# Will this change to a Trainium2 kernel pass its check?

The kernel runs 3 model parts in a row (aimv2, helium, llama1b) on the 8 cores of one Trainium2 chip. It is written with Tile and Bass and kept as a source tree under src/, which a build step joins into one file. The check builds it, runs it in the instruction-level simulator with the race detector on, and compares the outputs with a reference. The source before the change passes.

## The change

~~~diff
--- a/src/helium/loads.py
+++ b/src/helium/loads.py
@@ -11,9 +11,13 @@
 def load_angles(k, b):
     loads = [(raw, raw[:], k.ins[name][:, :].rearrange("(t p) c -> p t c", p=P)) for raw, name in ((b.cosn, "helium_cos"), (b.sinn, "helium_sin"))]
     k.stream.load("load_angles", loads)
+def load_queries(k, b, after):
+    k.stream.load("load_helium_q", rows(k, b, 0)[:1], after=after)
 def load_front(k, b, after):
     low, high = rows(k, b, 0), rows(k, b, 1)
-    k.stream.load("load_helium", [low[1], low[0], low[2], high[1], high[0], high[2]], after=after)
+    k.stream.load("load_helium", [low[1], high[0], low[2]], after=after)
+def load_upper(k, b, after):
+    k.stream.load("load_helium_up", rows(k, b, 1)[1:], after=after)
 def load_back(k, b, after):
     src = k.ins["helium_w_o"][:, :].rearrange("(k p) c -> p k c", p=P)
     k.stream.load("load_helium_o", pieces(b.wo, b.wo[:], src, 8), after=after)
--- a/src/llama1b/loads.py
+++ b/src/llama1b/loads.py
@@ -1,5 +1,5 @@
 from src.common.stream import pieces
-from src.common.types import CORES, P
+from src.common.types import P
 from src.llama1b.config import SEQS
 def load_cache(k, c, which, halves, after):
     src = k.ins[{"k": "llama1b_k_past", "v": "llama1b_v_past"}[which]][:, 0, :, :].rearrange("b (p t) e -> p b t e", p=P)
@@ -8,15 +8,11 @@
     k.stream.load("load_cache", [both[i] for i in halves], after=after)
 def pairs(ap):
     return ap.rearrange("(r p j) c -> p r (j c)", p=P, j=2)
-def queries(k, c, half):
-    r = slice(half * CORES // 2, (half + 1) * CORES // 2)
-    return c.wq, c.wq[:].rearrange("p (r j) c -> p r (j c)", j=2)[:, r, :], pairs(k.ins["llama1b_w_q"][:, :])[:, r, :]
 def load_queries(k, c, after):
-    k.stream.load("load_llama1b", [queries(k, c, 0)], after=after)
+    k.stream.load("load_llama1b", [(c.wq, c.wq[:].rearrange("p (r j) c -> p r (j c)", j=2), pairs(k.ins["llama1b_w_q"][:, :]))], after=after)
 def load_front(k, c, after):
     ins = k.ins
-    loads = [queries(k, c, 1)]
-    loads += [(c.wkv, c.wkv[:, :, i, :, :].rearrange("p r j c -> p r (j c)"), pairs(ins[f"llama1b_w_{name}"][:, :])) for i, name in enumerate("kv")]
+    loads = [(c.wkv, c.wkv[:, :, i, :, :].rearrange("p r j c -> p r (j c)"), pairs(ins[f"llama1b_w_{name}"][:, :])) for i, name in enumerate("kv")]
     for raw, name in ((c.cosn, "cos"), (c.sinn, "sin")):
         loads.append((raw, raw[:], ins[f"llama1b_{name}"][0:1, :].to_broadcast([P, 32])))
     k.stream.load("load_llama1b", loads, after=after)
--- a/src/schedule.py
+++ b/src/schedule.py
@@ -69,19 +69,19 @@
         (scores, a, 1), (a_qkv.products_v, a, (6, 7)), (scores, a, 2), (scores, a, 3), (exponents, a, 1), (values, a),
         (queries, a, 0, 1), (scores, a, 0), (exponents, a, 2),
         (warm, 4, 2), (divide, a, 1), (weights, a, 1), (exponents, a, 3), (warm, 5, 2), (copy, a, 1, dve), (mix, a, 1), (send_mix, a, 1),
+        (h_loads.load_queries, b, [a.mixs[1]]),
         (divide, a, 2), (weights, a, 2), (warm, 6, 1), (copy, a, 2, act), (exponents, a, 0), (mix, a, 2), (send_mix, a, 2),
-        (divide, a, 3), (weights, a, 3), (warm, 5, 2), (copy, a, 3, dve), (mix, a, 3), (send_mix, a, 3),
+        (divide, a, 3), (weights, a, 3), (warm, 5, 2), (copy, a, 3, dve), (mix, a, 3),
         (gains.turn, 4, 2), (divide, a, 0), gain(dve, a.wg, range(1)), (warm, 4, 1),
-        (project, a, 1), (send_x1, a, 1), (weights, a, 0), (copy, a, 0, act), gain(dve, a.wg, range(1, 5)), (warm, 4, 2), (mix, a, 0),
-        (project, a, 2), (send_x1, a, 2), gain(dve, a.wg, range(5, 8)), gain(act, a.wu, range(2)),
-        (project, a, 3), (send_x1, a, 3), (send_mix, a, 0), (h_loads.load_front, b, [a.x1s[3]]), gain(act, a.wu, range(2, 4)), (warm, 4, 6),
+        (project, a, 1), (send_x1, a, 1), (send_mix, a, 3), (weights, a, 0), (copy, a, 0, act), gain(dve, a.wg, range(1, 5)), (warm, 4, 2), (mix, a, 0),
+        (project, a, 2), (send_x1, a, 2), (h_loads.load_front, b, [a.x1s[2]]), gain(dve, a.wg, range(5, 8)), gain(act, a.wu, range(4)), (warm, 4, 6),
         (sq, a, 1, dve), gain(dve, a.wu, range(4, 8)),
         (up, a, 1, 0, range(4)), (sums, a, 1), (roots, a, 1), (up, a, 1, 0, range(4, 8)), (halve, a, 1), (activate, a, 1), (up, a, 1, 1), (multiply, a, 1),
-        (turn, a, 1), (down, a, 1, dve, act), (send_down, a, 1),
+        (turn, a, 1), (down, a, 1, dve, act), (send_down, a, 1), (h_loads.load_upper, b, [a.dns[1]]), (project, a, 3), (send_x1, a, 3), (send_mix, a, 0),
         (sq, a, 2, dve), (up, a, 2, 0), (h_weights.twice, b), (sums, a, 2), (roots, a, 2), scale(dve, 0, range(3)), (halve, a, 2), (activate, a, 2),
         (up, a, 2, 1), (sq, a, 3, act), scale(dve, 0, (3, 4)), (multiply, a, 2), (h_weights.angles, b, (4, 5)), (warm, 2, 3), (turn, a, 2),
         scale(act, 1, range(4)), (project, a, 0), scale(dve, 0, (5, 6, 7)), (warm, 2, 1),
-        (a_fold.run, a, 1), (a_fold.send, a, 1), scale(dve, 1, (5, 6, 7)), (down, a, 2, act, act),
+        (a_fold.run, a, 1), (a_fold.send, a, 1), (h_loads.load_back, b, [a.ys[1]]), (l_loads.load_queries, c, [a.ys[1]]), scale(dve, 1, (5, 6, 7)), (down, a, 2, act, act),
         (send_down, a, 2), scale(act, 1, (4,)), (h_weights.add_up, b, range(4)), (up, a, 3, 0), (sums, a, 3), (roots, a, 3),
         (h_weights.add_up, b, (5, 6, 7, 4)), (halve, a, 3), (activate, a, 3), (up, a, 3, 1), (send_x1, a, 0), (multiply, a, 3), (warm, 7, 1),
     ]
@@ -93,7 +93,7 @@
     swap, values, table, rotate, own = h_qkv.swap, h_qkv.values, h_norm.table, h_qkv.rotate, h_project.own_columns
     mix = lambda t, h: [(h_att.mix, b, t, h), (h_att.send, b, t, h)]
     return [
-        (sq, a, b, 0, act), (h_loads.load_back, b, [a.zR[0]]), (l_loads.load_queries, c, [a.zR[0]]),
+        (sq, a, b, 0, act),
         (products, a, b, 0, 0), (rounded, b, 0, 0), (sums, b, 0), (roots, b, 0), (products, a, b, 0, 1), (swap, b, 0, 0),
         (products, a, b, 0, 2), (rounded, b, 0, 1), (rotate, b, 0, 0), (swap, b, 0, 1), (values, b, 0), (spread, b, 0), (table, b, 0), (rotate, b, 0, 1), (own, a, b, 0),
         (warm, 4, 3),
@@ -101,20 +101,21 @@
         (divide, b, 0, 0), (divide, b, 0, 1), (weights, b, 0, 0, dve), (weights, b, 0, 1, act), (warm, 5, 1), *mix(0, 0), *mix(0, 1), (send_z, a, 2), (turn, a, 3),
         (down, a, 3, dve, act), (a_up.squares, a, 0, act), (up, a, 0, 0), (a_up.sums, a, 0), (a_up.roots, a, 0), (a_up.halve, a, 0), (a_up.activate, a, 0),
         (up, a, 0, 1), (send_down, a, 3), (a_up.multiply, a, 0), (a_fold.all_rows, a, 1, act, 3),
-        (h_project.run, b, 0), (l_loads.load_front, c, [b.mixb[0]]),
-        (sq, a, b, 1, dve), (l_enter.pick, b, c), (l_enter.send, c), (products, a, b, 1, 0), (rounded, b, 1, 0), (sums, b, 1), (roots, b, 1),
+        (h_project.run, b, 0),
+        (sq, a, b, 1, dve), (l_enter.pick, b, c), (l_enter.send, c), (l_loads.load_front, c, [c.xs]), (l_loads.load_cache, c, "k", [0, 1], [c.xs]), (products, a, b, 1, 0), (rounded, b, 1, 0), (sums, b, 1), (roots, b, 1),
         (products, a, b, 1, 1), (swap, b, 1, 0), (products, a, b, 1, 2), (rounded, b, 1, 1), (rotate, b, 1, 0), (swap, b, 1, 1), (values, b, 1),
         (spread, b, 1), (table, b, 1), (rotate, b, 1, 1), (own, a, b, 1), (fold, a, 3), (send_z, a, 3),
         (scores, b, 1, 0), (scores, b, 1, 1), (turn, a, 0), (l_qkv.tables, c),
-        (l_enter.gain, c), (l_loads.load_cache, c, "k", [0, 1], [c.xR]), (l_loads.load_cache, c, "v", [0, 1], [c.xR]), (l_loads.load_back, c, [c.xR]), (exponents, b, 1, 0), (exponents, b, 1, 1),
+        (l_enter.gain, c), (l_loads.load_cache, c, "v", [0, 1], [c.xR]), (l_loads.load_back, c, [c.xR]), (exponents, b, 1, 0), (exponents, b, 1, 1),
         (l_qkv.products, c, 0), (l_enter.sums, c), (l_enter.roots, c), (l_qkv.scale_tables, c), (divide, b, 1, 0), (divide, b, 1, 1),
         (l_qkv.products, c, 1), (l_qkv.rotate, c), (weights, b, 1, 0, act), (weights, b, 1, 1, act), keys[0], keys[1], keys[2], *mix(1, 0), *mix(1, 1),
-        (l_scores.spread, c), keys[3], (sq, a, b, 2, dve), (products, a, b, 2, 0), (rounded, b, 2, 0), (products, a, b, 2, 1), (sums, b, 2), (roots, b, 2),
-        (swap, b, 2, 0), (products, a, b, 2, 2), (rounded, b, 2, 1), (rotate, b, 2, 0), (values, b, 2), (spread, b, 2), (swap, b, 2, 1), (table, b, 2),
+        (l_scores.spread, c), keys[3], (l_scores.scores, c), (l_scores.exponents, c),
+        (sq, a, b, 2, dve), (products, a, b, 2, 0), (rounded, b, 2, 0), (products, a, b, 2, 1), (sums, b, 2), (roots, b, 2), (l_scores.divide, c),
+        (swap, b, 2, 0), (products, a, b, 2, 2), (l_mix.turn, c), (rounded, b, 2, 1), (rotate, b, 2, 0), (values, b, 2), (spread, b, 2), (swap, b, 2, 1), (table, b, 2),
         (rotate, b, 2, 1), (own, a, b, 2),
-        (h_project.send, b, 0), (outputs.store_y0, a, 1), (outputs.store_y1, b, 0), (l_scores.scores, c), (scores, b, 2, 0), (scores, b, 2, 1), (l_scores.exponents, c), (exponents, b, 2, 0), (l_scores.divide, c),
-        (down, a, 0, act, act), (a_fold.turn_rows, a, 2, 1), (send_down, a, 0), (exponents, b, 2, 1), (l_mix.turn, c), (warm, 0, 1), (divide, b, 2, 0),
-        (l_mix.values, c), (weights, b, 2, 0, act), (divide, b, 2, 1), (a_fold.copy_rows, a, 2, dve, 1), (l_mix.lift, c), (l_mix.send, c), *mix(2, 0), (weights, b, 2, 1, dve),
+        (h_project.send, b, 0), (outputs.store_y0, a, 1), (outputs.store_y1, b, 0), (l_mix.values, c), (scores, b, 2, 0), (scores, b, 2, 1), (l_mix.lift, c), (l_mix.send, c), (exponents, b, 2, 0),
+        (down, a, 0, act, act), (a_fold.turn_rows, a, 2, 1), (send_down, a, 0), (exponents, b, 2, 1), (divide, b, 2, 0),
+        (weights, b, 2, 0, act), (divide, b, 2, 1), (a_fold.copy_rows, a, 2, dve, 1), *mix(2, 0), (weights, b, 2, 1, dve),
         (warm, 2, 1), *mix(2, 1), (warm, 2, 1),
         (h_project.run, b, 1), (h_project.send, b, 1), (outputs.store_y0, a, 2),
         (l_project.run, b, c), (outputs.send_y2, c), (fold, a, 0), (h_project.run_first, b, 2), (a_fold.rows, a, 0), (a_fold.send_rows, a, 0),
~~~

## Review

The diff moves loads, sends and steps within the lists of src/schedule.py, and those lists set the order of the steps. Lines 1 to 80 of src/schedule.py reach into the first changed hunk. What stands around the moved load_front, send_mix and project entries?

~~~text
$ cat -n src/schedule.py | sed -n '1,80p'
1	from contextlib import ExitStack
2	from src import outputs
3	from src.aimv2 import attention as a_att
4	from src.aimv2 import fold as a_fold
5	from src.aimv2 import loads as a_loads
6	from src.aimv2 import mlp_down as a_down
7	from src.aimv2 import mlp_up as a_up
8	from src.aimv2 import norm as a_norm
9	from src.aimv2 import plan as a_plan
10	from src.aimv2 import project as a_project
11	from src.aimv2 import qkv as a_qkv
12	from src.common import arena, consts, exchange, gains
13	from src.common.core import Core
14	from src.common.play import CUT, play
15	from src.common.warm import warm
16	from src.helium import attention as h_att
17	from src.helium import loads as h_loads
18	from src.helium import norm as h_norm
19	from src.helium import plan as h_plan
20	from src.helium import project as h_project
21	from src.helium import qkv as h_qkv
22	from src.helium import weights as h_weights
23	from src.llama1b import cache as l_cache
24	from src.llama1b import enter as l_enter
25	from src.llama1b import loads as l_loads
26	from src.llama1b import mix as l_mix
27	from src.llama1b import plan as l_plan
28	from src.llama1b import project as l_project
29	from src.llama1b import qkv as l_qkv
30	from src.llama1b import scores as l_scores
31	def run(tc, ins, outs):
32	    with ExitStack() as stack:
33	        k = Core(tc, ins, outs, stack)
34	        a = a_plan.Plan(k.arena)
35	        b = h_plan.Plan(k.arena, a.receive_end)
36	        c = l_plan.Plan(k.arena, b.work_end, b.receive_end)
37	        k.gains = gains.Gains(k.arena, k.consts.end, arena.CONSTS_END)
38	        with exchange.opened(tc, a.received + b.received + c.received, 32) as k.exchange, tc.manual_schedule():
39	            play(k, "enter", enter(k, a, b, c))
40	            play(k, "aimv2", aimv2(k, a, b, c))
41	            play(k, "helium", helium(k, a, b, c))
42	def enter(k, a, b, c):
43	    dve = k.dve
44	    turn, copy, squares = a_norm.turn, a_norm.copy, a_norm.squares
45	    return [
46	        (a_loads.load_entry, a),
47	        (consts.first,), (warm, 7, 3), CUT,
48	        (consts.rest,), (h_weights.constants, b), CUT,
49	        (a_loads.load_mlp, a), (h_loads.load_angles, b),
50	        (warm, 7, 4), (turn, a, 0), (copy, a, 0, dve), (squares, a, 0), (warm, 7, 3), CUT,
51	        (gains.turn, 7, 1), (warm, 7, 1), CUT,
52	        (turn, a, 1), (copy, a, 1, dve), (squares, a, 1), (turn, a, 2), (copy, a, 2, dve), (squares, a, 2), (warm, 7, 1),
53	        (turn, a, 3), (copy, a, 3, dve), (squares, a, 3), (warm, 7, 4), (a_norm.roots, a),
54	        (a_loads.load_index,), (a_loads.load_own, a),
55	    ]
56	def aimv2(k, a, b, c):
57	    act, dve = k.act, k.dve
58	    scores, exponents, copy, mix, send_mix = a_att.scores, a_att.exponents, a_att.copy, a_att.mix, a_att.send
59	    divide, weights = a_att.divide, a_att.weights
60	    project, send_x1 = a_project.run, a_project.send
61	    gain = lambda lane, w, tiles: (a_up.gains, a, lane, w, tiles)
62	    scale = lambda lane, half, tiles: (h_weights.scale, b, lane, half, tiles)
63	    sq, up, sums, roots = a_up.squares, a_up.products, a_up.sums, a_up.roots
64	    halve, activate, multiply, turn, down, send_down = a_up.halve, a_up.activate, a_up.multiply, a_up.turn, a_down.run, a_down.send
65	    queries, keys, values = a_qkv.copy_queries, a_qkv.copy_keys, a_qkv.copy_values
66	    return [
67	        (a_qkv.gains_qk, a), (a_qkv.gains_v, a), (a_norm.diagonals, a), (a_qkv.products_qk, a),
68	        (a_qkv.products_v, a, range(6)), (queries, a, 1, 1), (keys, a), (queries, a, 2, 2),
69	        (scores, a, 1), (a_qkv.products_v, a, (6, 7)), (scores, a, 2), (scores, a, 3), (exponents, a, 1), (values, a),
70	        (queries, a, 0, 1), (scores, a, 0), (exponents, a, 2),
71	        (warm, 4, 2), (divide, a, 1), (weights, a, 1), (exponents, a, 3), (warm, 5, 2), (copy, a, 1, dve), (mix, a, 1), (send_mix, a, 1),
72	        (divide, a, 2), (weights, a, 2), (warm, 6, 1), (copy, a, 2, act), (exponents, a, 0), (mix, a, 2), (send_mix, a, 2),
73	        (divide, a, 3), (weights, a, 3), (warm, 5, 2), (copy, a, 3, dve), (mix, a, 3), (send_mix, a, 3),
74	        (gains.turn, 4, 2), (divide, a, 0), gain(dve, a.wg, range(1)), (warm, 4, 1),
75	        (project, a, 1), (send_x1, a, 1), (weights, a, 0), (copy, a, 0, act), gain(dve, a.wg, range(1, 5)), (warm, 4, 2), (mix, a, 0),
76	        (project, a, 2), (send_x1, a, 2), gain(dve, a.wg, range(5, 8)), gain(act, a.wu, range(2)),
77	        (project, a, 3), (send_x1, a, 3), (send_mix, a, 0), (h_loads.load_front, b, [a.x1s[3]]), gain(act, a.wu, range(2, 4)), (warm, 4, 6),
78	        (sq, a, 1, dve), gain(dve, a.wu, range(4, 8)),
79	        (up, a, 1, 0, range(4)), (sums, a, 1), (roots, a, 1), (up, a, 1, 0, range(4, 8)), (halve, a, 1), (activate, a, 1), (up, a, 1, 1), (multiply, a, 1),
80	        (turn, a, 1), (down, a, 1, dve, act), (send_down, a, 1),
~~~

Line 36 hands b.work_end and b.receive_end to the llama1b plan, and lines 73 to 77 show send_mix 3 ahead of project 1, and project 3 ahead of load_front; how an entry becomes instructions is not shown and stays open. The helium loads now start on other waits. Where does src/helium/plan.py, imported at line 19, place the tiles that those loads fill?

~~~text
$ cat -n src/helium/plan.py | sed -n '1,70p'
1	from src.common import arena
2	from src.common.places import Places, per
3	from src.common.types import BF16, CORES, F32, P
4	from src.helium.config import COLUMNS, HEADS, KT, OUT, OUT_KT, TILES
5	WEIGHTS = {
6	    "wqkv": ([P, KT, COLUMNS], BF16),
7	    "wtwin": ([P, KT, COLUMNS], BF16),
8	    "wo": ([P, OUT_KT, OUT], BF16),
9	}
10	WORK = {
11	    "cosn": ([P, TILES, 64], BF16),
12	    "sinn": ([P, TILES, 64], BF16),
13	    "twice": ([P, 2, TILES, 64, 2], BF16),
14	    "angles": ([P, 2, TILES * P], BF16),
15	    "onesf": ([P, P], F32),
16	    "qkT": ([P, HEADS + 1, TILES * P], BF16),
17	    "v": ([P, TILES, P], BF16),
18	    **per(TILES, "zown", [P, 2, P], BF16),
19	    **per(TILES, "diag", [P, P], F32),
20	    **per(2, "qkb", [P, 3 * P], BF16),
21	    **per(TILES, "mixsa", [P, P], BF16),
22	    **per(TILES, "mixsb", [P, P], BF16),
23	    **per(TILES - 1, "ys", [P, OUT], BF16),
24	    **per(2, "half", [P, P], BF16),
25	    **per(TILES, "mean", [P, 1], F32),
26	    **per(TILES, "r", [P, 1], F32),
27	    **per(TILES, "rq", [P, 1], F32),
28	    **per(TILES * HEADS, "shift", [P, 1], F32),
29	    **per(TILES * HEADS, "nmax", [P, 1], F32),
30	    **per(TILES * HEADS, "rsum", [P, 1], F32),
31	    **per(TILES * HEADS, "rinv", [P, 1], F32),
32	}
33	SOFTMAX = {**per(3, "P", [P, TILES * P], BF16), **per(3, "PT", [P, TILES, P], BF16)}
34	FOURTH = {"P3": ([P, TILES * P], BF16), "PT3": ([P, TILES, P], BF16)}
35	SQUARES = per(2, "sq", [P, KT, P], BF16)
36	ROTARY = {"turnA": ([P, 3, P], F32), "turnB": ([P, 3, P], F32)}
37	KEYS = {"turnK": ([P, P], F32)}
38	RECEIVE = {
39	    **per(TILES, "mixa", [P, CORES, P], BF16),
40	    **per(TILES, "mixb", [P, CORES, P], BF16),
41	    **per(TILES - 1, "yN", [P, CORES, OUT], BF16),
42	    **per(2, "halfN", [P, CORES, P], BF16),
43	}
44	class Plan(Places):
45	    def __init__(self, arena_, receive_at):
46	        super().__init__(arena_, "h_")
47	        self.at = {}
48	        self.lay(WEIGHTS, arena.WEIGHTS2, arena.WEIGHTS2_END)
49	        self.work_end = self.lay({**WORK, **KEYS}, arena.WORK2, arena.WORK2_END)
50	        self.lay(ROTARY, self.lay(SOFTMAX, arena.SOFTMAX1, arena.HEADS1), arena.HEADS1)
51	        self.lay(FOURTH, arena.WEIGHTS1 + 6 * arena.K, arena.WEIGHTS1 + 8 * arena.K)
52	        self.lay(SQUARES, arena.HEADS1, arena.HIDDEN1)
53	        self.receive_end = self.receive(RECEIVE, receive_at, arena.RECEIVE_END)
~~~

Line 48 puts wqkv, wtwin and wo from arena.WEIGHTS2, line 50 puts the softmax tiles from SOFTMAX1, and line 51 puts P3 and PT3 inside WEIGHTS1 at 6 to 8 K. Whether other tiles lie over WEIGHTS2 is not in those lines. Which byte ranges does src/common/arena.py give to WEIGHTS1, WEIGHTS2, HEADS1 and the others?

~~~text
$ cat -n src/common/arena.py | sed -n '1,60p'
1	from types import SimpleNamespace
2	from src.common.types import BF16, F32, P
3	SLAB = 207 * 1024
4	BANKS = 8
5	K = 1024
6	ENTRY, ENTRY_KEYS, ENTRY_END = 0, 16 * K, 24 * K
7	WEIGHTS1, WEIGHTS1_END = 24 * K, 49 * K
8	WORK1, WORK1_END = 49 * K, 88 * K
9	SOFTMAX1 = WORK1
10	HEADS1 = WORK1 + 8 * K
11	HIDDEN1, HIDDEN1_END = WORK1 + 12 * K, WORK1 + 12 * K + 7040
12	DOWN1 = WORK1_END - 11 * K
13	WEIGHTS2, WEIGHTS2_END = 88 * K, 112 * K
14	TWIN2, TWIN2_END = WEIGHTS2 + 8 * K, WEIGHTS2 + 16 * K
15	WORK2, WORK2_END = 112 * K, 132 * K
16	CONSTS, CONSTS_END = 132 * K, 136 * K
17	RECEIVE, RECEIVE_END = 136 * K, 206 * K
18	assert RECEIVE_END <= SLAB
19	AIMV2 = SimpleNamespace(
20	    rows=(0, 1, 2, 3), q=4, k=5, v=6, table=7,
21	    scores=(0, 1, 2, 3), weights=(4, 7), mix=(5, 6), project=(7, 1, 2, 3),
22	    gate=(4, 4, 6, 4), up=(5, 5, 7, 5), hidden=(0, 1), third=(4, 4, 6, 4), down=((6, 7), (2, 3), (2, 3), (2, 3)),
23	    fold=(2, 6, 2, 2), out=(2, 3, 3, 3),
24	)
25	HELIUM = SimpleNamespace(
26	    norm=(1, 0), raw=((6, 7), (6, 7), (4, 5)), swapped=(4, 5, 7), scores=((6, 7), (6, 7), (4, 5)), weights=(0, 1), project=(2, 5), halves=(7, 6),
27	)
28	LLAMA1B = SimpleNamespace(chain=3, qkv=2, past=2, values=2, keys=(6, 4, 5, 2))
29	class Arena:
30	    def __init__(self, nc, stack):
31	        self.nc = nc
32	        self.slab = stack.enter_context(nc.sbuf_tensor("slab", [P, SLAB // 2], BF16))
33	        self.base = nc.sbuf_base - SLAB
34	        self.bank = [stack.enter_context(nc.psum_tensor(f"bank{i}", [P, 512], F32)) for i in range(BANKS)]
35	        self.used = {}
36	    def place(self, name, shape, dtype, at, end=SLAB):
37	        size = 2 if dtype == BF16 else 4
38	        for n in shape[1:]:
39	            size *= n
40	        assert at % 64 == 0 and at + size <= end, (name, at, size, end)
41	        tensor = self.nc.alloc_sbuf_tensor_at(name, list(shape), dtype, offset=self.base + at)
42	        self.used[name] = (at, at + size)
43	        return tensor, -(-(at + size) // 64) * 64
44	    def lay(self, places, at, end, prefix=""):
45	        out = {}
46	        for name, (shape, dtype) in places.items():
47	            out[name], at = self.place(prefix + name, shape, dtype, at, end)
48	        return out, at
49	def wide(bank):
50	    return bank.bitcast(BF16)
~~~

Line 36 of src/schedule.py builds the llama1b plan from b.work_end and b.receive_end, and the diff moves the wq and k cache loads earlier and the wkv load from behind (h_project.run, b, 0) to behind (l_enter.send, c). Where does src/llama1b/plan.py place those tiles, and over which helium or aimv2 regions?

~~~text
$ cat -n src/llama1b/plan.py | sed -n '1,70p'
1	from src.common import arena
2	from src.common.places import Places, per
3	from src.common.types import BF16, CORES, F32, P
4	from src.llama1b.config import GROUP, HEAD, HEADS, KT, OUT, PAIRS, PAST, QUARTERS, ROWS, SEQS, TILES
5	CACHE = {
6	    **per(2, "kc", [P, SEQS // 2, TILES, HEAD], BF16),
7	    "keysT": ([P, PAIRS, PAST], BF16),
8	    "vc": ([P, SEQS, TILES, HEAD], BF16),
9	}
10	FRONT_A = {"wq": ([P, KT, HEADS * HEAD], BF16)}
11	FRONT_B = {"wkv": ([P, CORES, 2, 2, HEAD], BF16)}
12	BACK = {"wo": ([P, KT, OUT], BF16)}
13	EARLY = {
14	    "cosn": ([P, 32], BF16),
15	    "sinn": ([P, 32], BF16),
16	    "xs": ([P, 2, SEQS], BF16),
17	    "ownT": ([SEQS, QUARTERS, P], BF16),
18	    "mixq": ([P, QUARTERS, HEAD], BF16),
19	    "trigr": ([P, 2, 2, 32], F32),
20	}
21	TURN_A = {"turnA": ([P, HEADS + 1, HEAD], F32), "vnew": ([SEQS, HEAD], BF16)}
22	TURN_B = {"turnB": ([P, HEADS + 1, HEAD], F32), "knew": ([P, SEQS], BF16)}
23	TURNED = {"turned": ([P, HEADS + 1, HEAD], BF16)}
24	SPREAD = {
25	    "spread": ([P, PAIRS * GROUP], BF16),
26	    "trig": ([P, 2, 2, 32], F32),
27	    "vparts": ([P, HEAD], BF16),
28	}
29	TAIL = {
30	    "sq": ([P, KT, SEQS], BF16),
31	    "xg": ([P, KT, GROUP], BF16),
32	    "weights": ([P, PAST + SEQS], BF16),
33	    "weightsT": ([P, TILES, ROWS], BF16),
34	    "mixs": ([P, 2, SEQS], BF16),
35	    "ys": ([SEQS, OUT], BF16),
36	    "mean": ([P, 1], F32),
37	    "r": ([P, 1], F32),
38	    "nmax": ([P, 3], F32),
39	    "rsum": ([P, 3], F32),
40	    "rinv": ([P, 1], F32),
41	}
42	RECEIVE = {"xR": ([P, CORES, 2, SEQS], BF16), "mixR": ([P, CORES, 2, SEQS], BF16), "yN": ([SEQS, CORES, OUT], BF16)}
43	class Plan(Places):
44	    def __init__(self, arena_, work_at, receive_at):
45	        super().__init__(arena_, "l_")
46	        self.at = {}
47	        self.lay(CACHE, arena.ENTRY, arena.ENTRY_END)
48	        self.lay(FRONT_A, arena.TWIN2, arena.TWIN2_END)
49	        self.lay(SPREAD, self.lay(FRONT_B, arena.WEIGHTS1, arena.WEIGHTS1 + 4 * arena.K), arena.WEIGHTS1 + 6 * arena.K)
50	        self.lay(BACK, arena.RECEIVE, arena.RECEIVE + 8 * arena.K)
51	        self.lay(EARLY, work_at, arena.WORK2_END)
52	        rows = arena.HIDDEN1
53	        self.lay(TURN_A, rows, rows + 1408)
54	        self.lay(TURN_B, rows + 2 * 1408, rows + 3 * 1408)
55	        self.lay(TURNED, rows + 4 * 1408, rows + 4 * 1408 + 704)
56	        self.lay(TAIL, self.receive(RECEIVE, receive_at, arena.RECEIVE_END), arena.SLAB)
~~~

Line 14 of arena.py and line 48 of the llama1b plan put wq at WEIGHTS2 plus 8 to 16 K, inside the helium weights; line 49 puts wkv at the start of WEIGHTS1, and lines 47 and 50 put the cache on ENTRY and wo on RECEIVE. The diff loads wq before h_weights.add_up. Which lines of src/helium use wtwin, wqkv and wo, and what do KT and COLUMNS equal?

~~~text
$ grep -rnE 'def |wtwin|wqkv|\.wo\b|KT =|COLUMNS =|OUT =|OUT_KT =|TILES =|HEADS =|\b(KT|COLUMNS), |= range' src/helium
src/helium/norm.py:5:def squares(k, a, b, t, lane):
src/helium/norm.py:11:def sums(k, b, t):
src/helium/norm.py:14:def roots(k, b, t):
src/helium/norm.py:16:def spread(k, b, t):
src/helium/norm.py:22:def table(k, b, t):
src/helium/config.py:1:TOKENS, HEAD, HEADS = 384, 128, 2
src/helium/config.py:2:TILES = TOKENS // 128
src/helium/config.py:3:KT = 8
src/helium/config.py:4:OUT = 256
src/helium/config.py:5:OUT_KT = 16
src/helium/config.py:6:COLUMNS = 512
src/helium/config.py:11:def z_tile(a, t):
src/helium/project.py:6:def own_columns(k, a, b, t):
src/helium/project.py:9:def parts(b, t, h, cols):
src/helium/project.py:11:    return [(mix[:, r, :], b.wo[:, HEADS * r + h, cols]) for r in range(CORES)]
src/helium/project.py:12:def run_first(k, b, t):
src/helium/project.py:20:    k.pe.over(b.mixa[t], b.wo, b.zown[t], *(k.bank[number] for number in HALVES))
src/helium/project.py:21:def run_half(k, b, t, j):
src/helium/project.py:25:    k.pe.over(b.mixb[t], b.wo, k.bank[number])
src/helium/project.py:29:def send_half(k, b, j):
src/helium/project.py:31:def send(k, b, t):
src/helium/project.py:33:def run(k, b, t):
src/helium/project.py:43:    k.pe.over(b.mixa[t], b.mixb[t], b.wo, b.zown[t])
src/helium/plan.py:4:from src.helium.config import COLUMNS, HEADS, KT, OUT, OUT_KT, TILES
src/helium/plan.py:6:    "wqkv": ([P, KT, COLUMNS], BF16),
src/helium/plan.py:7:    "wtwin": ([P, KT, COLUMNS], BF16),
src/helium/plan.py:35:SQUARES = per(2, "sq", [P, KT, P], BF16)
src/helium/plan.py:45:    def __init__(self, arena_, receive_at):
src/helium/attention.py:5:def slot(t, h):
src/helium/attention.py:7:def scores(k, b, t, h):
src/helium/attention.py:15:def exponents(k, b, t, h):
src/helium/attention.py:21:def divide(k, b, t, h):
src/helium/attention.py:24:def weights(k, b, t, h, lane):
src/helium/attention.py:30:def mix(k, b, t, h):
src/helium/attention.py:38:def send(k, b, t, h):
src/helium/weights.py:3:def scale(k, b, lane, half, tiles):
src/helium/weights.py:4:    tensor = (b.wqkv, b.wtwin)[half]
src/helium/weights.py:15:def add_up(k, b, tiles):
src/helium/weights.py:18:        b.at["added", i] = k.dve.add(k.nc.vector.tensor_tensor(b.wqkv[:, i, :], b.wqkv[:, i, :], b.wtwin[:, i, :], ALU.add))
src/helium/weights.py:19:    k.dve.over(b.wqkv, b.wtwin)
(59 lines in all)
~~~

The twice, angles, scale and add_up entries of h_weights stand between the loads in the diff. What does src/helium/weights.py read and write in each, and does add_up still need bytes of wtwin after the new place of the wq load?

~~~text
$ cat -n src/helium/weights.py | sed -n '1,50p'
1	from src.common.types import ACT, ALU, P
2	from src.helium.config import GAIN, TILES
3	def scale(k, b, lane, half, tiles):
4	    tensor = (b.wqkv, b.wtwin)[half]
5	    k.take(lane, "gains2")
6	    for i in tiles:
7	        w, column = tensor[:, i, :], GAIN + 8 * half + i
8	        g = k.consts.gains2[:, column : column + 1]
9	        if lane is k.act:
10	            n = lane.add(k.nc.scalar.activation(w, w, ACT.Copy, scale=g))
11	        else:
12	            n = lane.add(k.nc.vector.tensor_scalar(w, w, g, None, ALU.mult))
13	        b.at["scaled", half, i] = n
14	    lane.over(tensor)
15	def add_up(k, b, tiles):
16	    for i in tiles:
17	        k.dve.wait(b.at.get(("scaled", 0, i)), b.at["scaled", 1, i])
18	        b.at["added", i] = k.dve.add(k.nc.vector.tensor_tensor(b.wqkv[:, i, :], b.wqkv[:, i, :], b.wtwin[:, i, :], ALU.add))
19	    k.dve.over(b.wqkv, b.wtwin)
20	def twice(k, b):
21	    for i, raw in enumerate((b.cosn, b.sinn)):
22	        for s in range(2):
23	            n = k.pool.add(k.nc.gpsimd.tensor_copy(b.twice[:, i, :, :, s], raw[:]))
24	    b.at["twice"] = n
25	    k.pool.over(b.cosn, b.sinn, b.twice)
26	def angles(k, b, numbers):
27	    nc = k.nc
28	    k.pe.wait(b.at["twice"])
29	    for i, number in enumerate(numbers):
30	        bank = k.bank[number]
31	        k.take(k.pe, number)
32	        for t in range(TILES):
33	            source = b.twice[:, i, t, :, :].rearrange("p i s -> p (i s)")
34	            inst = nc.tensor.matmul(bank[:, t * P : (t + 1) * P], source, k.consts.ident[:], start=t == 0, stop=t == TILES - 1)
35	        n = k.pe.add(inst)
36	        k.pe.over(b.twice)
37	        k.act.wait(n)
38	        n = k.act.add(nc.scalar.copy(b.angles[:, i, :], bank[:, 0 : TILES * P]))
39	        k.give(n, number, "angles")
40	        k.act.over(bank, b.angles)
41	def constants(k, b):
42	    k.pool.add(k.nc.gpsimd.memset(b.onesf[:], 1.0))
43	    k.pool.over(b.onesf)
~~~

The loads that the diff moves take an after list. How does src/common/stream.py, imported by src/llama1b/loads.py, turn that list into waits and queue order?

~~~text
$ cat -n src/common/stream.py | sed -n '1,60p'
1	RING = 12
2	class Stream:
3	    def __init__(self, tc):
4	        self.tc, self.nc = tc, tc.nc
5	        self.ring = [tc.alloc_semaphore(f"load{i}") for i in range(RING)]
6	        self.next = 0
7	    def load(self, name, loads, queue="sync", after=()):
8	        done, count, engine = {}, {}, getattr(self.nc, queue)
9	        with self.tc.tile_critical(name=name, done=done):
10	            if after:
11	                engine.keepalive_nop([engine.lower_ap(t[:]) for t in after])
12	                done[self.ring[self.next % RING], 16] = [t[:] for t in after]
13	            for tensor, dst, src in loads:
14	                i = self.next % RING
15	                self.next += 1
16	                count[i] = count.get(i, 0) + 16
17	                engine.dma_start(dst, src).then_inc(self.ring[i], 16)
18	                done.setdefault((self.ring[i], count[i]), []).append(tensor[:])
19	def pieces(tensor, dst, src, step):
20	    n = dst.shape[1]
21	    return [(tensor, dst[:, i : min(i + step, n)], src[:, i : min(i + step, n)]) for i in range(0, n, step)]
~~~

Lines 3 and 6 of the helium config block give KT 8 and COLUMNS 512, so wtwin spans WEIGHTS2 plus 8 to 16 K, the same bytes as wq; add_up reads wtwin at line 18, and load puts its after list into a keepalive. Hazards: wq over live wtwin, the ring counts, wkv over WEIGHTS1, k cache over ENTRY, exchange order. Which lines of src/common hold the code of play?

~~~text
$ grep -rnE . src/common/play.py
1:CUT = "cut"
2:OUTSIDE = ("send", "store", "load", "close")
3:def play(k, name, steps):
4:    inside, count = [], 0
5:    def flush():
6:        nonlocal count
7:        if inside:
8:            with k.section(f"{name}{count}"):
9:                for fn, *args in inside:
10:                    fn(k, *args)
11:            inside.clear()
12:            count += 1
13:    for step in steps:
14:        if step == CUT:
15:            flush()
16:        elif step[0].__name__.split("__")[-1].startswith(OUTSIDE):
17:            flush()
18:            step[0](k, *step[1:])
19:        else:
20:            inside.append(step)
21:    flush()
~~~

The load code names tile_critical with a done dictionary, and whether a second load into bytes of a live tile is ordered by it is not shown. What do the definitions of src/common/core.py say?

~~~text
$ grep -rnE . src/common/core.py
1:from src.common.arena import Arena
2:from src.common.consts import Consts
3:from src.common.lanes import Lanes
4:from src.common.stream import Stream
5:class Core(Lanes):
6:    def __init__(self, tc, ins, outs, stack):
7:        super().__init__(tc)
8:        self.nc, self.ins, self.outs = tc.nc, ins, outs
9:        self.arena = Arena(tc.nc, stack)
10:        self.bank = self.arena.bank
11:        self.consts = Consts(self.arena, self.touched)
12:        self.stream = Stream(tc)
13:        self.exchange = None
14:        self.held, self.busy = {}, set()
15:    def take(self, lane, *names):
16:        self.wait_for(lane, *names)
17:        for name in names:
18:            if isinstance(name, int):
19:                assert name not in self.busy, f"bank {name} is still in use"
20:                self.busy.add(name)
21:    def wait_for(self, lane, *names):
22:        assert not self.busy & set(names), f"of banks {names} one is still in use"
23:        lane.wait(*(self.held.get(name) for name in names))
24:    def give(self, mark, *names):
25:        for name in names:
26:            self.held[name] = mark
27:            self.busy.discard(name)
28:        return mark
~~~

Lines 16 to 20 of play.py show that each load or send closes the running section, so wq is issued in its list place; core.py line 19 refuses a bank taken while busy. Neither file shows how sections order accesses of a tile, which stays open. What does over declare to Tile for each tile?

~~~text
$ grep -rnE . src/common/lanes.py
1:from contextlib import contextmanager
2:from dataclasses import dataclass
3:@dataclass(frozen=True)
4:class Mark:
5:    lane: "Lane"
6:    section: int
7:    n: int
8:def flat(marks):
9:    for m in marks:
10:        if isinstance(m, tuple):
11:            yield from flat(m)
12:        elif m is not None:
13:            yield m
14:class Lane:
15:    def __init__(self, tc, engine, name):
16:        self.engine, self.sem = engine, tc.alloc_semaphore(name)
17:        self.n, self.section, self.done = 0, 0, None
18:    def begin(self, section, done):
19:        self.n, self.section, self.done = 0, section, done
20:    def add(self, inst):
21:        inst.then_inc(self.sem, 1)
22:        self.n += 1
23:        return Mark(self, self.section, self.n)
24:    def wait(self, *marks):
25:        last = {}
26:        for m in flat(marks):
27:            if m.section == self.section and m.n > last.get(m.lane.sem.num, m).n - 1:
28:                last[m.lane.sem.num] = m
29:        for m in last.values():
30:            self.engine.wait_ge(m.lane.sem, m.n)
31:    def over(self, *tensors):
32:        self.done.setdefault((self.sem, self.n), []).extend(t[:] for t in tensors)
33:class Lanes:
34:    def __init__(self, tc):
35:        nc = tc.nc
36:        self.tc, self.sections = tc, 0
37:        self.touched = {}
38:        self.pe = Lane(tc, nc.tensor, "pe")
39:        self.act = Lane(tc, nc.scalar, "act")
40:        self.dve = Lane(tc, nc.vector, "dve")
(54 lines in all)
~~~

Lines 27 and 32 of lanes.py show that marks order only within one section and over hands tensors to Tile in done, so add_up gets no wait of its own against the wq load. Wq and wtwin share all 8 K bytes, with scale and add_up later in the list. Which lib lines treat a read through a tensor whose bytes were overwritten by another one?

~~~text
$ grep -rnE '(overwrit|another tensor|other tensor|stale|uninit|unwritten|never written|not written|no longer|clobber|owner|poison|RaceDetector|isnan)' lib/concourse
(library or docs, not printed)
~~~

How a read through another tensor over the same bytes is treated stays open. What does docs say of overlapping tensors in tile_critical?

~~~text
$ grep -rnE '(tile_critical|alloc_sbuf_tensor_at).{0,200}|([Oo]verlap|same (bytes|memory)|another tensor).{0,120}(tile|tensor|order|depend|race|read)' docs
(library or docs, not printed)
~~~

Line 154 of docs/trainium-docs/programming-models/02-tile.md says that tensors placed by alloc_sbuf_tensor_at on shared bytes under different names count as aliases, and that accesses to them are ordered outside a critical section's body and at its edges. Thus wq is likely written in list order before scale and add_up read wtwin. Open: whether the simulator reports the read itself, ring counts, wkv over WEIGHTS1, k cache over ENTRY, exchange order, moved banks. Does the check report a bad read?

## Verdict

1. The change moves l_loads.load_queries from the start of the helium list to behind (a_fold.send, a, 1), ahead of scale(dve, 1, (5, 6, 7)), scale(act, 1, (4,)) and both h_weights.add_up entries.
2. Memory: wqkv and wtwin each take 8 * 512 * 2 = 8192 bytes (helium/plan.py:6-7, config lines 3 and 6), laid from WEIGHTS2, so wtwin fills WEIGHTS2 + 8 K to + 16 K. That is TWIN2 (arena.py:14), where llama1b/plan.py:48 puts wq.
3. Before, wq was loaded in the helium list, played after the whole aimv2 list (schedule.py:40-41), so add_up had read wtwin.
4. Now weights.py:7-12 and 18 read wtwin after the load. play.py:16-18 closes the section and issues the load in its place. The a.ys[1] wait in stream.py:10-12 names no use of wtwin.
5. Marks order only inside a section (lanes.py:27). Tile orders accesses to tensors that alloc_sbuf_tensor_at placed on shared bytes under different names, outside a critical section's body and at its edges (02-tile.md:154), so this is likely no race: the load goes first, then scale and add_up read bytes that now belong to wq. This hazard likely fires.
6. Open, weighed as less: ring counts of stream.py, wkv over WEIGHTS1, k cache over ENTRY, the send order, and banks of the moved steps.
7. Whether the simulator stops at the read or only the output comparison fails was not read; a bad read is likelier.

Forecast: bad read.

## The check

~~~text
tile_stack_aimv2_helium_llama1b.py: 45 modules, 1727 lines
E   concourse.bass_interp.WorkerFailure: Worker process crashed during simulation: 1 (exit code 1), 2 (exit code 1), 3 (exit code 1), 4 (exit code 1), 5 (exit code 1), 7 (exit code 1)
E   Worker 1 raised RuntimeError: Attempt to read data for sbuf tensor timed_kernel/h_wtwin_223 (id: 136) accessed memory that's potentially conflicting with
E     - timed_kernel/l_wq_310 (debug: Some(OpDebugInfo(OpDebugInfoData { op_name: None, tensorizer_id: None, filename: Some("tile_stack_aimv2_helium_llama1b.py"), lineno: Some(56), bass_funcname: Some("common_arena__Arena.place"), kernel_name: Some("test_tile_stack_aimv2_helium_llama1b:timed_kernel"), 
E    [len(self.mem_ids) = 257]
E   caused by RuntimeError: in instruction I-1226: OpDebugInfo(OpDebugInfoData { op_name: None, tensorizer_id: None, filename: Some("tile_stack_aimv2_helium_llama1b.py"), lineno: Some(1193), bass_funcname: Some("helium_weights__scale"), kernel_name: Some("test_tile_stack_aimv2_helium_llama1b:timed_kernel"), 
E   (The other workers' errors are in this exception's `raised`, and on stderr.)
1 failed
~~~

## Finding the cause

The check reported a bad read: scale, at instruction I-1226, read h_wtwin where l_wq had been written. The wq load has to stand after add_up, and send_x1 of tile 0 already closes a section there. Where are ys, x1s and zR of aimv2 placed, and which lines touch ys?

~~~text
$ grep -rnE 'ys\b|zR|x1s|self\.lay|self\.place|"dns?"' src/aimv2
src/aimv2/project.py:13:    k.dve.add(nc.vector.tensor_copy(p.x1s[t][:], out))
src/aimv2/project.py:14:    k.dve.over(p.x1s[t])
src/aimv2/project.py:18:    k.exchange.gather(p.x1R[t][:], p.x1s[t][:], "R p c -> S p R c")
src/aimv2/plan.py:36:    **per(TILES, "x1s", [P, P], BF16),
src/aimv2/plan.py:37:    **per(TILES, "ys", [P, P], BF16),
src/aimv2/plan.py:50:DOWN = {**per(TILES, "dns", [P, KT, P], BF16), **per(TILES, "hidT", [P, 3, P], BF16)}
src/aimv2/plan.py:55:    **per(TILES - 1, "zR", [P, CORES, P], BF16),
src/aimv2/plan.py:62:        self.lay(ENTRY, arena.ENTRY, arena.ENTRY_KEYS)
src/aimv2/plan.py:63:        self.lay(TURNED, arena.ENTRY_KEYS, arena.ENTRY_END)
src/aimv2/plan.py:64:        self.lay(SQUARES, arena.ENTRY_KEYS, arena.ENTRY_END)
src/aimv2/plan.py:65:        self.lay(WEIGHTS, arena.WEIGHTS1, arena.WEIGHTS1_END)
src/aimv2/plan.py:66:        self.lay(SOFTMAX, arena.SOFTMAX1, arena.HEADS1)
src/aimv2/plan.py:67:        self.lay(HEADS, arena.HEADS1, arena.HIDDEN1)
src/aimv2/plan.py:68:        self.lay(ROWS, arena.HIDDEN1, arena.HIDDEN1_END)
src/aimv2/plan.py:69:        self.lay(WORK, arena.HIDDEN1_END, arena.DOWN1)
src/aimv2/plan.py:70:        self.lay(DOWN, arena.DOWN1, arena.WORK1_END)
src/aimv2/fold.py:11:    p.at["folded", t] = n = k.dve.add(nc.vector.tensor_tensor(p.ys[t][:], out, p.x1f[t][:], ALU.add))
src/aimv2/fold.py:13:    k.dve.over(bank, p.x1f[t], p.ys[t])
src/aimv2/fold.py:15:    k.exchange.gather(p.zR[t - 1][:], p.ys[t][:], "R p c -> S p R c")
src/aimv2/fold.py:20:        inst = k.nc.tensor.transpose(out[:, r, :], p.zR[t - 1][:, r, :], k.consts.ident[:])
src/aimv2/fold.py:22:    k.pe.over(p.zR[t - 1], k.bank[number])
src/aimv2/fold.py:38:    n = k.pe.add(nc.tensor.transpose(out, p.ys[t][:], k.consts.ident[:]))
src/aimv2/fold.py:39:    k.pe.over(p.ys[t])
src/aimv2/qkv.py:52:def copy_keys(k, p):
~~~

The patch moves the wq load within src/schedule.py, so its exact lines are needed. Which lines of src/schedule.py now hold add_up, send_x1, load_queries and load_back?

~~~text
$ grep -rnE 'add_up|send_x1|load_queries|load_back|load_front|load_upper' src/schedule.py
60:    project, send_x1 = a_project.run, a_project.send
72:        (h_loads.load_queries, b, [a.mixs[1]]),
76:        (project, a, 1), (send_x1, a, 1), (send_mix, a, 3), (weights, a, 0), (copy, a, 0, act), gain(dve, a.wg, range(1, 5)), (warm, 4, 2), (mix, a, 0),
77:        (project, a, 2), (send_x1, a, 2), (h_loads.load_front, b, [a.x1s[2]]), gain(dve, a.wg, range(5, 8)), gain(act, a.wu, range(4)), (warm, 4, 6),
80:        (turn, a, 1), (down, a, 1, dve, act), (send_down, a, 1), (h_loads.load_upper, b, [a.dns[1]]), (project, a, 3), (send_x1, a, 3), (send_mix, a, 0),
84:        (a_fold.run, a, 1), (a_fold.send, a, 1), (h_loads.load_back, b, [a.ys[1]]), (l_loads.load_queries, c, [a.ys[1]]), scale(dve, 1, (5, 6, 7)), (down, a, 2, act, act),
85:        (send_down, a, 2), scale(act, 1, (4,)), (h_weights.add_up, b, range(4)), (up, a, 3, 0), (sums, a, 3), (roots, a, 3),
86:        (h_weights.add_up, b, (5, 6, 7, 4)), (halve, a, 3), (activate, a, 3), (up, a, 3, 1), (send_x1, a, 0), (multiply, a, 3), (warm, 7, 1),
105:        (sq, a, b, 1, dve), (l_enter.pick, b, c), (l_enter.send, c), (l_loads.load_front, c, [c.xs]), (l_loads.load_cache, c, "k", [0, 1], [c.xs]), (products, a, b, 1, 0), (rounded, b, 1, 0), (sums, b, 1), (roots, b, 1),
109:        (l_enter.gain, c), (l_loads.load_cache, c, "v", [0, 1], [c.xR]), (l_loads.load_back, c, [c.xR]), (exponents, b, 1, 0), (exponents, b, 1, 1),
~~~

Line 86 has the last add_up before (send_x1, a, 0), and project.py line 13 shows dve writing x1s. The k cache load at line 105 now precedes products of tile 1 and stays open: it lands on ENTRY. Which tiles does the aimv2 plan place in ENTRY and in WEIGHTS1, and where do ys lie?

~~~text
$ cat -n src/aimv2/plan.py | sed -n '1,80p'
1	from src.aimv2.config import HIDDEN, KT, PARTS, STEP, TILES, TOKENS
2	from src.common import arena
3	from src.common.places import Places, per
4	from src.common.types import BF16, CORES, F32, P
5	ENTRY = {
6	    **per(TILES, "x", [P, KT * P], BF16),
7	    **per(2, "junk", [P, KT * P], BF16),
8	    "diag": ([P, 2, TILES, P], BF16),
9	    "table": ([P, TOKENS], F32),
10	}
11	TURNED = {"hT": ([P, KT, TOKENS], BF16)}
12	SQUARES = per(TILES, "sq", [P, KT, P], BF16)
13	WEIGHTS = {
14	    **per(PARTS, "w1", [P, 2, STEP, P], BF16),
15	    "w1v": ([P, KT, P], BF16),
16	    "wo": ([P, KT, P], BF16),
17	    "wg": ([P, KT, HIDDEN], BF16),
18	    "wu": ([P, KT, HIDDEN], BF16),
19	    "wd": ([P, 3, KT * P], BF16),
20	}
21	SOFTMAX = {**per(TILES, "P", [P, TOKENS], BF16), **per(TILES, "PT", [P, TILES, P], BF16)}
22	HEADS = {
23	    "qT": ([P, TOKENS], BF16),
24	    "kT": ([P, TOKENS], BF16),
25	    "v": ([P, TILES, P], BF16),
26	}
27	ROWS = {
28	    **per(2, "tanh", [P, HIDDEN], F32),
29	    **per(2, "gate", [P, HIDDEN], F32),
30	    **per(2, "hid", [P, HIDDEN], BF16),
31	}
32	WORK = {
33	    "xs": ([P, TILES, P], BF16),
34	    **per(TILES, "mixs", [P, P], BF16),
35	    **per(TILES, "x1f", [P, P], F32),
36	    **per(TILES, "x1s", [P, P], BF16),
37	    **per(TILES, "ys", [P, P], BF16),
38	    **per(TILES, "yn", [P, P], BF16),
39	    "ssq": ([P, TILES], F32),
40	    "r": ([P, TILES], F32),
41	    "high": ([P, TILES], BF16),
42	    "low": ([P, TILES], F32),
43	    **per(TILES, "nmax", [P, 1], F32),
44	    **per(TILES, "rsum", [P, 1], F32),
45	    **per(TILES, "rinv", [P, 1], F32),
46	    **per(TILES, "mean", [P, 1], F32),
47	    **per(TILES, "rh", [P, 1], F32),
48	    **per(TILES, "c", [P, 1], F32),
49	}
50	DOWN = {**per(TILES, "dns", [P, KT, P], BF16), **per(TILES, "hidT", [P, 3, P], BF16)}
51	RECEIVE = {
52	    **per(TILES, "mixR", [P, CORES, P], BF16),
53	    **per(TILES, "x1R", [P, CORES, P], BF16),
54	    **per(TILES, "dnR", [P, CORES, P], BF16),
55	    **per(TILES - 1, "zR", [P, CORES, P], BF16),
56	    **per(TILES, "yN", [P, CORES, P], BF16),
57	}
58	class Plan(Places):
59	    def __init__(self, arena_):
60	        super().__init__(arena_, "a_")
61	        self.at = {}
62	        self.lay(ENTRY, arena.ENTRY, arena.ENTRY_KEYS)
63	        self.lay(TURNED, arena.ENTRY_KEYS, arena.ENTRY_END)
64	        self.lay(SQUARES, arena.ENTRY_KEYS, arena.ENTRY_END)
65	        self.lay(WEIGHTS, arena.WEIGHTS1, arena.WEIGHTS1_END)
66	        self.lay(SOFTMAX, arena.SOFTMAX1, arena.HEADS1)
67	        self.lay(HEADS, arena.HEADS1, arena.HIDDEN1)
68	        self.lay(ROWS, arena.HIDDEN1, arena.HIDDEN1_END)
69	        self.lay(WORK, arena.HIDDEN1_END, arena.DOWN1)
70	        self.lay(DOWN, arena.DOWN1, arena.WORK1_END)
71	        self.receive_end = self.receive(RECEIVE, arena.RECEIVE, arena.RECEIVE_END)
~~~

The same hazard of a load over live bytes may exist for the k cache. Which lines of src use the squares, turned and z tiles, and the helium function z_tile?

~~~text
$ grep -rnE 'z_tile|\.kc\b|zT|\.turned|def z|x1f|"vc"|\.sq\[|\.xT|\.kc\[' src
src/aimv2/project.py:15:    k.give(k.dve.add(nc.vector.tensor_copy(p.x1f[t][:], out)), number)
src/aimv2/project.py:16:    k.dve.over(bank, p.x1f[t])
src/aimv2/plan.py:35:    **per(TILES, "x1f", [P, P], F32),
src/aimv2/fold.py:11:    p.at["folded", t] = n = k.dve.add(nc.vector.tensor_tensor(p.ys[t][:], out, p.x1f[t][:], ALU.add))
src/aimv2/fold.py:13:    k.dve.over(bank, p.x1f[t], p.ys[t])
src/aimv2/mlp_up.py:16:    p.at["squared", t] = norms.square(k, lane, p.sq[t][:], p.x1R[t][:])
src/aimv2/mlp_up.py:17:    lane.over(p.x1R[t], p.sq[t])
src/aimv2/mlp_up.py:29:    p.at["summed", t] = norms.sums(k, TURN[turn_of(t) % 2], p.sq[t], STAT, p.at["squared", t])
src/outputs.py:14:    early = a.mixR + a.x1R + a.dnR + a.zR + b.mixa + b.mixb + b.yN[:1] + [c.xR, c.mixR, *c.kc, c.vc, c.wo, c.wq, c.wkv, b.wo]
src/llama1b/plan.py:8:    "vc": ([P, SEQS, TILES, HEAD], BF16),
src/llama1b/enter.py:27:    c.at["squared"] = k.dve.add(k.nc.vector.tensor_tensor(c.sq[:], x, x, ALU.mult))
src/llama1b/enter.py:33:    squares = c.sq[:].rearrange("p j b -> p (j b)")
src/llama1b/enter.py:41:    n = k.dve.add(k.nc.vector.scalar_tensor_tensor(c.sq[:], squares, EPS / KT / consts.STAT[STAT], own, ALU.add, ALU.mult, accum_out=c.mean[:]))
src/llama1b/cache.py:6:    nc, bank, half = k.nc, k.bank[number], c.kc[first // (PAIRS // 2)]
src/llama1b/scores.py:15:            nc.tensor.matmul(out[s * HEAD : (s + 1) * HEAD, h, :], c.turned[:, h, :], groups[:], start=h == 0, stop=h == HEADS)
src/llama1b/scores.py:18:    pe.over(c.turned, c.vparts)
src/llama1b/loads.py:7:    both = [(c.kc[i], c.kc[i][:], src[:, i * n : (i + 1) * n]) for i in range(2)] if which == "k" else pieces(c.vc, c.vc[:], src, n)
src/llama1b/qkv.py:44:    c.at["rotated"] = dve.add(nc.vector.tensor_tensor(c.turned[:], c.turnA[:], c.turnB[:], ALU.add))
src/llama1b/qkv.py:47:    dve.over(k.bank[BANK], c.r, c.trigr, c.vparts, c.turnA, c.turnB, c.turned)
src/helium/norm.py:4:from src.helium.config import EPS, SCALE, STAT, z_tile
src/helium/norm.py:6:    received, z = z_tile(a, t)
src/helium/norm.py:7:    sq = b.sq[t % 2]
src/helium/norm.py:12:    b.at["summed", t] = n = norms.sums(k, HELIUM.norm[t % 2], b.sq[t % 2], STAT, b.at["squared", t])
src/helium/config.py:11:def z_tile(a, t):
src/helium/qkv.py:4:from src.helium.config import HEADS, KT, z_tile
src/helium/qkv.py:9:    received, z = z_tile(a, t)
~~~

The llama1b cache tiles start at ENTRY, where aimv2 lays x, junk, diag and table; ys lies in WORK, apart from TWIN2. The wq load has to come after the last add_up at line 86, and send_x1 there already ends a section. Does the kernel pass with the load behind it?

The simulator names a read of h_wtwin in helium_weights__scale whose bytes were last written through l_wq. Both tensors take WEIGHTS2 + 8 K to + 16 K: wtwin follows the 8192 bytes of wqkv (src/helium/plan.py:6-7 and 48), and wq is laid on TWIN2 (src/llama1b/plan.py:48). The change put (l_loads.load_queries, c, [a.ys[1]]) on line 84 of src/schedule.py, ahead of scale(dve, 1, (5, 6, 7)) on line 84, scale(act, 1, (4,)) on line 85 and add_up on lines 85 and 86, which still read wtwin. In this run wq was loaded first, and scale then read its bytes as wtwin. Before the change the load stood in the helium list, after the last add_up.

~~~diff
--- a/src/schedule.py
+++ b/src/schedule.py
@@ -81,9 +81,9 @@
         (sq, a, 2, dve), (up, a, 2, 0), (h_weights.twice, b), (sums, a, 2), (roots, a, 2), scale(dve, 0, range(3)), (halve, a, 2), (activate, a, 2),
         (up, a, 2, 1), (sq, a, 3, act), scale(dve, 0, (3, 4)), (multiply, a, 2), (h_weights.angles, b, (4, 5)), (warm, 2, 3), (turn, a, 2),
         scale(act, 1, range(4)), (project, a, 0), scale(dve, 0, (5, 6, 7)), (warm, 2, 1),
-        (a_fold.run, a, 1), (a_fold.send, a, 1), (h_loads.load_back, b, [a.ys[1]]), (l_loads.load_queries, c, [a.ys[1]]), scale(dve, 1, (5, 6, 7)), (down, a, 2, act, act),
+        (a_fold.run, a, 1), (a_fold.send, a, 1), (h_loads.load_back, b, [a.ys[1]]), scale(dve, 1, (5, 6, 7)), (down, a, 2, act, act),
         (send_down, a, 2), scale(act, 1, (4,)), (h_weights.add_up, b, range(4)), (up, a, 3, 0), (sums, a, 3), (roots, a, 3),
-        (h_weights.add_up, b, (5, 6, 7, 4)), (halve, a, 3), (activate, a, 3), (up, a, 3, 1), (send_x1, a, 0), (multiply, a, 3), (warm, 7, 1),
+        (h_weights.add_up, b, (5, 6, 7, 4)), (halve, a, 3), (activate, a, 3), (up, a, 3, 1), (send_x1, a, 0), (l_loads.load_queries, c, [a.ys[1]]), (multiply, a, 3), (warm, 7, 1),
     ]
 def helium(k, a, b, c):
     act, dve = k.act, k.dve
~~~

The bad read of h_wtwin should disappear, because every scale and add_up entry of the list stands before the wq load. The kernel likely passes; the moved send orders, load ring counts and banks were not worked through and remain the risk.

~~~text
tile_stack_aimv2_helium_llama1b.py: 45 modules, 1727 lines
Relative error of output 0 in the simulator: 3.684e-03
Relative error of output 1 in the simulator: 6.046e-03
Relative error of output 2 in the simulator: 7.646e-03
1 passed
~~~

The fix was run again with one part left out at a time (lines of the changed kernel):
- src/schedule.py:84: needed; without it: E   concourse.bass_interp.WorkerFailure: Worker process crashed during simulation: 1 (exit code 1), 2 (exit code 1), 3 (exit code 1), 5 (exit code 1), 6 (exit code 1), 7 (exit code 1), 8 (exit code 1)
- src/schedule.py:86: needed; without it: E   concourse.bass_interp.WorkerFailure: Worker process crashed during simulation: 1 (exit code 1), 2 (exit code 1), 3 (exit code 1), 4 (exit code 1), 5 (exit code 1), 6 (exit code 1), 7 (exit code 1)

## Why

In src/llama1b/plan.py line 48, wq lies on TWIN2, the bytes of wtwin from src/helium/plan.py. The change put the wq load on line 84 of src/schedule.py, ahead of scale(dve, 1, (5, 6, 7)), scale(act, 1, (4,)) and both add_up entries, which still use wtwin. The run stopped in helium_weights__scale: its read of h_wtwin conflicted with l_wq. With the load moved behind (send_x1, a, 0) on line 86, after the last add_up, and the other moves kept, the kernel passed. With the early load left in beside the later one, the run failed; the printed line names no tensor. The runs do not isolate which later entry would fail alone.

Here a wq load ahead of the last scale and add_up entries on wtwin failed, and with the only wq load behind them the kernel passed.

Read before the verdict: src/schedule.py:1-80, src/helium/plan.py:1-70, src/common/arena.py:1-60, src/llama1b/plan.py:1-70, src/helium/weights.py:1-50, src/common/stream.py:1-60.
